# Will this change to a Trainium2 kernel pass its check?

The kernel runs 3 model parts in a row (pythia1b, helium, granmoe) on the 8 cores of one Trainium2 chip. It is written with Tile and Bass and kept as a source tree under src/, which a build step joins into one file. The check builds it, runs it in the instruction-level simulator with the race detector on, and compares the outputs with a reference. The source before the change passes.

## The change

~~~diff
--- a/src/schedule.py
+++ b/src/schedule.py
@@ -43,6 +43,7 @@
     p = k.py
     with Section(k) as s:
         k.stream.run(s, helium_load.gate_up(k, 0))
+        k.stream.run(s, helium_load.gate_up(k, 1))
         scores.emit(k, s)
         up.tiles(k, s, LATE, (0, 1))
         mix.turn(k, s, LATE)
@@ -73,11 +74,9 @@
         up.tiles(k, s, EARLY, (3, 4, 5, 6, 7))
         rows.turn(k, s, p.own[LATE], p.rows[LATE])
 def helium(k):
-    p = k.py
     with Section(k) as s:
         gains = helium_norm.gains(k, s)
         wait(k.nc.sync, gains[8])
-        k.stream.run(s, helium_load.gate_up(k, 1))
         gate.emit(k, s, gains, helium_norm.squares(k, s), range(4))
     with Section(k) as s:
         gate.emit(k, s, None, None, range(4, 7))
@@ -87,8 +86,6 @@
         k.stream.run(s, granmoe_load.projections(k))
         k.stream.run(s, granmoe_load.cache(k, "v"))
         k.stream.run(s, granmoe_load.output(k))
-    k.x.gather_rows(p.all_rows[LATE][:, :, :], p.rows[LATE][:])
-    rows.store(k, k.nc.sync, p.all_rows[LATE], k.outs[0], 192)
     with Section(k) as s:
         helium_down.tiles(k, s, range(8))
     k.x.send(k.he.last_recv[:], k.he.last[:], repeat="R p d t -> S p R d t")
@@ -98,34 +95,36 @@
     k.x.send(k.he.recv_dram[:, :, :, :], k.he.part[:], rearrange="R p (S a) t -> S p R a t")
 def granmoe(k):
     p = k.py
+    k.x.gather_rows(p.all_rows[LATE][:, :, :], p.rows[LATE][:])
     with Section(k) as s:
         down.tiles(k, s, EARLY, EVEN)
     k.x.scatter_parts(p.recv[EARLY][0][:], p.part[EARLY][0][:])
     with Section(k) as s:
+        mark = k.stream.load(s, k.he.recv, k.he.recv[:], k.he.recv_dram[:, :, :, :])
+        s.frees(mark, k.he.recv_dram)
         keys.pairs(k, s, range(12))
-        down.tiles(k, s, EARLY, ODD[:2])
+        down.tiles(k, s, EARLY, ODD[:3])
         h, squared = granmoe_norm.rows(k, s)
-        down.tiles(k, s, EARLY, ODD[2:3])
+        down.tiles(k, s, EARLY, ODD[3:4])
         root = granmoe_norm.root(k, s, squared)
         there = granmoe_project.emit(k, s, h, root)
-        down.tiles(k, s, EARLY, ODD[3:4])
+        down.tiles(k, s, EARLY, ODD[4:5])
         new = granmoe_project.turn(k, s, there)
-        down.tiles(k, s, EARLY, ODD[4:5])
+        down.tiles(k, s, EARLY, ODD[5:6])
         there = granmoe_scores.emit(k, s)
-        down.tiles(k, s, EARLY, ODD[5:7])
-        there = granmoe_mix.turn(k, s, there)
-        down.tiles(k, s, EARLY, ODD[7:8])
+        down.tiles(k, s, EARLY, ODD[6:8])
     k.x.scatter_parts(p.recv[EARLY][1][:], p.part[EARLY][1][:])
     with Section(k) as s:
-        mark = k.stream.load(s, k.he.recv, k.he.recv[:], k.he.recv_dram[:, :, :, :])
-        s.frees(mark, k.he.recv_dram)
+        there = granmoe_mix.turn(k, s, there)
+        marks = [helium_fold.tile(k, s, 0)]
+        there = granmoe_mix.values(k, s, there, new)
+        marks.append(helium_fold.tile(k, s, 1))
+        output.project(k, s, there)
+    k.x.send(k.gr.recv[:], k.gr.part[:], repeat="R p n -> S p R n")
     with Section(k) as s:
-        there = granmoe_mix.values(k, s, there, new)
-        marks = [helium_fold.tile(k, s, j) for j in range(2)]
-        output.project(k, s, there)
         rows.turn(k, s, k.he.own, k.he.rows, *marks)
-    k.x.send(k.gr.recv[:], k.gr.part[:], repeat="R p n -> S p R n")
     k.x.gather_rows(k.he.all_rows[:], k.he.rows[:])
+    rows.store(k, k.nc.sync, p.all_rows[LATE], k.outs[0], 192)
 def ends(k):
     p = k.py
     with Section(k) as s:
~~~

## Review

The change moves the helium gate_up load, the gather of LATE rows, the reload of helium parts and several granmoe steps between sections. This read is to show the current order of the steps in the schedule: which sections and transfers surround each moved line?

~~~text
$ cat -n src/schedule.py | sed -n '1,80p'
1	from src.common import rows, setup
2	from src.common.exchange import Exchange
3	from src.common.kernel import Kernel
4	from src.common.order import Section, wait
5	from src.granmoe import keys, load as granmoe_load, mix as granmoe_mix, norm as granmoe_norm, output, project as granmoe_project
6	from src.granmoe import rotation, scores as granmoe_scores
7	from src.granmoe.plan import Plan as GranmoePlan
8	from src.helium import down as helium_down, fold as helium_fold, gate, load as helium_load, norm as helium_norm
9	from src.helium.plan import Plan as HeliumPlan
10	from src.pythia1b import down, fold, load, mix, norm, project, scores, tables, up
11	from src.pythia1b.config import EARLY, LATE
12	from src.pythia1b.plan import Plan as PythiaPlan
13	EVEN, ODD = range(0, 16, 2), range(1, 16, 2)
14	def run(tc, ins, outs):
15	    k = Kernel(tc, ins, outs)
16	    setup.place(k)
17	    k.py, k.he, k.gr = PythiaPlan(k), HeliumPlan(k), GranmoePlan(k)
18	    targets = [*k.py.recv[LATE], *k.py.recv[EARLY], *k.py.y, k.he.last_recv, k.gr.recv, k.he.all_rows, k.py.all_rows[EARLY]]
19	    drams = [k.he.recv_dram[:, :, :, :], k.py.all_rows[LATE][:, :, :]]
20	    with tc.manual_schedule():
21	        k.x = Exchange(k, [t[:] for t in targets] + drams, 14)
22	        first_rows(k)
23	        attention_and_late_rows(k)
24	        late_exchange(k)
25	        helium(k)
26	        granmoe(k)
27	        ends(k)
28	        k.x.close()
29	    k.arena.close()
30	def first_rows(k):
31	    weights = load.weights(k)
32	    setup.early(k)
33	    with Section(k) as s:
34	        load.rows(k, s)
35	        k.stream.batch(s, k.small[0], k.vectors[0].loads(), k.nc.scalar)
36	        k.stream.batch(s, k.small[1], k.vectors[1].loads() + load.angles(k) + granmoe_load.angles(k), k.nc.sync)
37	        k.stream.run(s, weights)
38	        norm.emit(k, s)
39	    load.residual(k)
40	    project.emit(k)
41	    rotation.emit(k)
42	def attention_and_late_rows(k):
43	    p = k.py
44	    with Section(k) as s:
45	        k.stream.run(s, helium_load.gate_up(k, 0))
46	        scores.emit(k, s)
47	        up.tiles(k, s, LATE, (0, 1))
48	        mix.turn(k, s, LATE)
49	        up.tiles(k, s, LATE, (2,))
50	        mix.values(k, s, LATE)
51	        up.tiles(k, s, LATE, (3,))
52	        mix.turn(k, s, EARLY)
53	        up.tiles(k, s, LATE, (4,))
54	        mix.values(k, s, EARLY)
55	        up.tiles(k, s, LATE, (5, 6, 7))
56	        s.frees(k.mark["scores"], p.q, p.k)
57	    with Section(k) as s:
58	        tables.residual(k, s)
59	    for j, which in enumerate((EVEN, ODD)):
60	        with Section(k) as s:
61	            down.tiles(k, s, LATE, which)
62	        k.x.scatter_parts(p.recv[LATE][j][:], p.part[LATE][j][:])
63	def late_exchange(k):
64	    p = k.py
65	    with Section(k) as s:
66	        up.tiles(k, s, EARLY, (0, 1, 2))
67	        fold.tile(k, s, LATE, 0)
68	    k.x.gather_tiles(p.y[0][:], p.own[LATE][0][:])
69	    with Section(k) as s:
70	        fold.tile(k, s, LATE, 1)
71	    k.x.gather_tiles(p.y[1][:], p.own[LATE][1][:])
72	    with Section(k) as s:
73	        up.tiles(k, s, EARLY, (3, 4, 5, 6, 7))
74	        rows.turn(k, s, p.own[LATE], p.rows[LATE])
75	def helium(k):
76	    p = k.py
77	    with Section(k) as s:
78	        gains = helium_norm.gains(k, s)
79	        wait(k.nc.sync, gains[8])
80	        k.stream.run(s, helium_load.gate_up(k, 1))
~~~

The lines show the order of steps up to line 80: gate_up(k, 1) runs at line 80 in the helium section, behind the wait on gains[8] at line 79. This read asks what follows line 80 in the schedule.

~~~text
$ cat -n src/schedule.py | sed -n '80,141p'
80	        k.stream.run(s, helium_load.gate_up(k, 1))
81	        gate.emit(k, s, gains, helium_norm.squares(k, s), range(4))
82	    with Section(k) as s:
83	        gate.emit(k, s, None, None, range(4, 7))
84	        keys.pad(k, s)
85	        k.stream.run(s, helium_load.down(k))
86	        k.stream.run(s, granmoe_load.cache(k, "k"))
87	        k.stream.run(s, granmoe_load.projections(k))
88	        k.stream.run(s, granmoe_load.cache(k, "v"))
89	        k.stream.run(s, granmoe_load.output(k))
90	    k.x.gather_rows(p.all_rows[LATE][:, :, :], p.rows[LATE][:])
91	    rows.store(k, k.nc.sync, p.all_rows[LATE], k.outs[0], 192)
92	    with Section(k) as s:
93	        helium_down.tiles(k, s, range(8))
94	    k.x.send(k.he.last_recv[:], k.he.last[:], repeat="R p d t -> S p R d t")
95	    with Section(k) as s:
96	        helium_down.tiles(k, s, range(8, 16))
97	        output.zeros(k, s)
98	    k.x.send(k.he.recv_dram[:, :, :, :], k.he.part[:], rearrange="R p (S a) t -> S p R a t")
99	def granmoe(k):
100	    p = k.py
101	    with Section(k) as s:
102	        down.tiles(k, s, EARLY, EVEN)
103	    k.x.scatter_parts(p.recv[EARLY][0][:], p.part[EARLY][0][:])
104	    with Section(k) as s:
105	        keys.pairs(k, s, range(12))
106	        down.tiles(k, s, EARLY, ODD[:2])
107	        h, squared = granmoe_norm.rows(k, s)
108	        down.tiles(k, s, EARLY, ODD[2:3])
109	        root = granmoe_norm.root(k, s, squared)
110	        there = granmoe_project.emit(k, s, h, root)
111	        down.tiles(k, s, EARLY, ODD[3:4])
112	        new = granmoe_project.turn(k, s, there)
113	        down.tiles(k, s, EARLY, ODD[4:5])
114	        there = granmoe_scores.emit(k, s)
115	        down.tiles(k, s, EARLY, ODD[5:7])
116	        there = granmoe_mix.turn(k, s, there)
117	        down.tiles(k, s, EARLY, ODD[7:8])
118	    k.x.scatter_parts(p.recv[EARLY][1][:], p.part[EARLY][1][:])
119	    with Section(k) as s:
120	        mark = k.stream.load(s, k.he.recv, k.he.recv[:], k.he.recv_dram[:, :, :, :])
121	        s.frees(mark, k.he.recv_dram)
122	    with Section(k) as s:
123	        there = granmoe_mix.values(k, s, there, new)
124	        marks = [helium_fold.tile(k, s, j) for j in range(2)]
125	        output.project(k, s, there)
126	        rows.turn(k, s, k.he.own, k.he.rows, *marks)
127	    k.x.send(k.gr.recv[:], k.gr.part[:], repeat="R p n -> S p R n")
128	    k.x.gather_rows(k.he.all_rows[:], k.he.rows[:])
129	def ends(k):
130	    p = k.py
131	    with Section(k) as s:
132	        fold.tile(k, s, EARLY, 0)
133	    with Section(k) as s:
134	        there = fold.tile(k, s, EARLY, 1)
135	        rows.turn(k, s, p.own[EARLY], p.rows[EARLY], there)
136	    k.x.gather_rows(p.all_rows[EARLY][:], p.rows[EARLY][:])
137	    with Section(k) as s:
138	        output.finish(k, s)
139	    k.nc.scalar.dma_start(out=k.outs[2][:, :], in_=k.gr.rows[:])
140	    rows.store(k, k.nc.sync, k.he.all_rows, k.outs[1], 0)
141	    rows.store(k, k.nc.sync, p.all_rows[EARLY], k.outs[0], 0)
~~~

Lines 90 to 141 show the gather of LATE rows and its store before helium down, and the reload of recv_dram at line 120 after the second EARLY scatter. The schedule uses Section, wait, frees and marks. This read asks what each of them orders between engines and sections.

~~~text
$ cat -n src/common/order.py | sed -n '1,52p'
1	class Count:
2	    def __init__(self, tc, name):
3	        self.name, self.sem = name, tc.alloc_semaphore(name)
4	        self.n = 0
5	        self.entry = 0
6	        self.seen = {}
7	    def up(self, inst, after=None, by=1):
8	        if after is not None and after[1] > after[0].entry:
9	            inst.wait_op(after[0].sem, after[1] - after[0].entry, "sem-ge")
10	        inst.then_inc(self.sem, by)
11	        self.n += by
12	        return self, self.n
13	def wait(engine, *marks):
14	    for mark in marks:
15	        if mark is None:
16	            continue
17	        count, value = mark
18	        if value > count.entry and value > count.seen.get(engine, 0):
19	            engine.wait_ge(count.sem, value - count.entry)
20	            count.seen[engine] = value
21	class Section:
22	    def __init__(self, k):
23	        self.k, self.done, self.last, self.constants = k, {}, {}, {}
24	    def __enter__(self):
25	        for count in self.k.counts:
26	            count.entry = count.n
27	            count.seen = {}
28	        self.guard = self.k.tc.tile_critical(done=self.done)
29	        self.guard.__enter__()
30	        self.banks = {}
31	        self.k.section = self
32	        return self
33	    def frees(self, mark, *tensors):
34	        count, value = mark
35	        assert value > count.entry, "a mark from before this section"
36	        for t in tensors:
37	            before = self.last.get((t.name, count.name))
38	            self.last[t.name, count.name] = (count, max(value, before[1] if before else 0), t)
39	    def __exit__(self, *exc):
40	        if exc[0] is None:
41	            for bank in self.banks.values():
42	                if bank.free is not None and bank.free[1] > bank.free[0].entry:
43	                    self.frees(bank.free, bank.tensor)
44	            for count, value, t in self.last.values():
45	                self.done.setdefault((count.sem, value - count.entry), []).append(t[:])
46	            for count in self.k.counts:
47	                if count.n > count.entry:
48	                    self.done.setdefault((count.sem, count.n - count.entry), [])
49	            if self.done:
50	                self.done[next(iter(self.done))].extend(t[:] for t in self.constants.values())
51	            self.k.section = None
52	        return self.guard.__exit__(*exc)
~~~

Marks from before a section are skipped at order.py lines 8 and 18. The schedule calls send, scatter_parts and gather_rows on the exchange. This read asks which semaphores and waits each transfer uses.

~~~text
$ cat -n src/common/exchange.py | sed -n '1,20p'
1	ALL = [list(range(8))]
2	class Exchange:
3	    def __init__(self, k, targets, slots):
4	        self.k = k
5	        self.guard = k.tc.collective(replica_groups=ALL, shared_outs=targets, sems=slots)
6	        self.cc = self.guard.__enter__()
7	        self.slot = 0
8	    def close(self):
9	        self.guard.__exit__(None, None, None)
10	    def send(self, dst, src, **pattern):
11	        sem = self.cc.sems[self.slot]
12	        self.slot += 1
13	        inc = self.cc.remote_dma_broadcast_einops(dst, src, remote_sem=sem, **pattern)
14	        self.cc.wait_inc(sem, inc, acquire=[dst])
15	    def scatter_parts(self, dst, src):
16	        self.send(dst, src, rearrange="R p S t -> S p R t")
17	    def gather_tiles(self, dst, src):
18	        self.send(dst, src, repeat="R p t -> S p R t")
19	    def gather_rows(self, dst, src):
20	        self.send(dst, src, repeat="R p t f -> S p t (R f)")
~~~

This read asks where the pythia tiles lie and in which phases they live.

~~~text
$ cat -n src/pythia1b/plan.py | sed -n '1,39p'
1	from src.common.names import BF, F32, P
2	from src.pythia1b.config import FF_TILES, HALF, K, Q, ROWS
3	class Plan:
4	    def __init__(self, k):
5	        a = k.arena.place
6	        self.w_k = a("early", 0, "w_k", [P, K, 256], BF, (0, 2))
7	        self.w_q = a("early", 8192, "w_q", [P, K, 256], BF, (0, 2))
8	        self.w_v = a("early", 16384, "w_v", [P, K, 256], BF, (0, 2))
9	        self.x = [a("early", 24576 + 4096 * i, f"x{i}", [P, 2048], BF, (0, 1)) for i in range(3)]
10	        self.xt = a("early", 36864, "xt", [P, K, ROWS], BF, (1, 2))
11	        self.ha = a("early", 49152, "ha", [P, K, ROWS], BF, (1, 2))
12	        self.hm = a("hm", 0, "hm", [P, K, ROWS], BF, (1, 6))
13	        self.w_o = a("mlp", 0, "w_o", [P, 2, 2048], BF, (0, 9))
14	        self.w_up = [a("mlp", 8192 * (1 + i), f"w_up{i}", [P, 4, 1024], BF, (0, 6)) for i in range(4)]
15	        self.w_down = [a("mlp", 8192 * (5 + i), f"w_down{i}", [P, 2, 2048], BF, (0, 9)) for i in range(4)]
16	        self.stats = a("att", 5376, "stats", [P, 3, 4, 6], F32, (1, 1))
17	        self.mv = a("att", 5664, "mv", [P, 3, 5], F32, (1, 1))
18	        self.soft = a("const", 1536, "soft", [Q, 4, 4], F32, (3, 4))
19	        self.bias = a("const", 1600, "bias_od", [P, 2], F32, (0, 10))
20	        self.xc = a("att", 0, "xc", [P, 3, 256], BF, (1, 6))
21	        self.angles = [a("att", 1536 + 384 * i, f"angles{i}", [P, 3, 64], BF, (0, 1)) for i in range(2)]
22	        self.xct = a("att", 2304, "xct", [P, 2, ROWS], BF, (0, 10))
23	        self.cos = a("att", 3840, "cos", [64, ROWS], BF, (0, 2))
24	        self.sin = a("att", 4608, "sin", [64, ROWS], BF, (0, 2))
25	        self.k = a("att", 5376, "k", [P, 2, ROWS], BF, (2, 4))
26	        self.q = a("att", 6912, "q", [P, 2, ROWS], BF, (2, 4))
27	        self.v = a("att", 8448, "v", [P, 3, 256], BF, (2, 4))
28	        self.turn = a("att", 9984, "turn", [64, 2, ROWS], F32, (2, 2))
29	        self.p = [a("att", 9984 + 768 * i, f"p{i}", [Q, ROWS], BF, (3, 4)) for i in range(4)]
30	        self.pt = [a("att", 3840, "pt_early", [P, 2, HALF], BF, (4, 4)), a("att", 13056, "pt_late", [P, 3, HALF], BF, (4, 4))]
31	        self.mix = [a("att", 1536, "mix_early", [P, 2, HALF], BF, (4, 9)), a("att", 4608, "mix_late", [P, 2, HALF], BF, (4, 5))]
32	        self.hid = [[a("hid", 3072 * (1 - h) + 384 * f, f"hid{h}{f}", [P, HALF], BF, (4, 5) if h else (6, 9)) for f in range(FF_TILES)] for h in range(2)]
33	        self.part = [[a("part", 3072 * j, f"part{h}{j}", [P, 8, HALF], BF, (5, 6) if h else (9, 10)) for j in range(2)] for h in range(2)]
34	        self.recv = [None, [a("late", 3072 * j, f"recv1{j}", [P, 8, HALF], BF, (0, 6)) for j in range(2)]]
35	        self.recv[0] = [a("late", 3072 * j, f"recv0{j}", [P, 8, HALF], BF, (7, 10)) for j in range(2)]
36	        self.y = [a("late", 6144 + 3072 * j, f"y{j}", [P, 8, HALF], BF, (0, 9)) for j in range(2)]
37	        self.own = [[a("small", 6144 + 768 * (1 - h) + 384 * j, f"own{h}{j}", [P, HALF], BF, (5, 10)) for j in range(2)] for h in range(2)]
38	        self.rows = [a("small", 8448 + 1024 * (1 - h), f"rows{h}", [Q, 2, 256], BF, (6, 10)) for h in range(2)]
39	        self.all_rows = [a("early", 32768, "all_rows0", [Q, 2, 2048], BF, (9, 10)), k.nc.dram_tensor("y0_rows1", [Q, 2, 2048], BF)]
~~~

This read asks where the helium tiles lie, which phases they declare and which tiles share their bytes.

~~~text
$ cat -n src/helium/plan.py | sed -n '1,23p'
1	from src.common.names import BF, F32, P
2	from src.helium.config import FF, K, PARTS, ROWS
3	class Plan:
4	    def __init__(self, k):
5	        a = k.arena.place
6	        self.w_gate = [a("early", at, f"w_gate{i}", [P, K, PARTS[i][1]], BF, (3, 7)) for i, at in enumerate((0, 32768))]
7	        self.w_up = [a("early", at, f"h_w_up{i}", [P, K, PARTS[i][1]], BF, (3, 7)) for i, at in enumerate((16384, 44544))]
8	        self.w_down = [a("mlp", 8192 * (1 + i), f"h_w_down{i}", [P, 2, 2048], BF, (7, 8)) for i in range(3)]
9	        self.w_down.append(a("mlp", 32768, "h_w_down3", [P, 1, 2048], BF, (7, 8)))
10	        self.g = [a("early", 56320 + 768 * i, f"g{i}", [P, ROWS], F32, (7, 7)) for i in range(2)]
11	        self.u = [a("early", 57856 + 768 * i, f"u{i}", [P, ROWS], F32, (7, 7)) for i in range(2)]
12	        self.root = a("early", 59392, "root", [P, ROWS], F32, (7, 7))
13	        self.sq = [a("hm", 9216 + 1536 * i, f"sq{i}", [P, 4, ROWS], BF, (7, 7)) for i in range(2)]
14	        self.h = [a("part", 6144 + 3072 * j, f"h{j}", [P, 8, ROWS], BF, (7, 7)) for j in range(2)]
15	        self.hid = [a("hid", 384 * f, f"h_hid{f}", [P, ROWS], BF, (7, 8)) for f in range(len(FF))]
16	        self.part = a("part", 6144, "h_part", [P, 16, ROWS], BF, (8, 9))
17	        self.recv = a("early", 8192, "h_recv", [P, 8, 2, ROWS], BF, (9, 10))
18	        self.recv_dram = k.nc.dram_tensor("h_recv_dram", [P, 8, 2, ROWS], BF)
19	        self.last = a("small", 11520, "last_part", [P, 8, 24], BF, (8, 9))
20	        self.last_recv = a("small", 0, "last_recv", [P, 8, 8, 24], BF, (0, 9))
21	        self.own = [a("small", 7680 + 384 * j, f"h_own{j}", [P, ROWS], BF, (9, 10)) for j in range(2)]
22	        self.rows = a("small", 10496, "h_rows", [96, 2, 256], BF, (9, 10))
23	        self.all_rows = a("early", 24576, "h_all_rows", [96, 2, 2048], BF, (9, 10))
~~~

Helium plan lines 6 and 7 place w_gate1 and h_w_up1 at early 32768 and 44544 with phases (3, 7). The change also moves granmoe steps across sections. This read asks where the granmoe tiles lie and in which phases they live.

~~~text
$ cat -n src/granmoe/plan.py | sed -n '1,30p'
1	from src.common.names import BF, F32, P
2	from src.granmoe.config import K, KEYS, PAIRS, ROWS
3	class Plan:
4	    def __init__(self, k):
5	        a = k.arena.place
6	        self.w_q = a("tail", 0, "g_w_q", [P, K, P], BF, (0, 9))
7	        self.w_kv = a("tail", 2048, "g_w_kv", [P, K, P], BF, (0, 9))
8	        self.rot = a("tail", 4096, "g_rot", [P, 3, P], BF, (0, 9))
9	        self.sel = a("hid", 0, "g_sel", [P, 2, P], BF, (0, 2))
10	        self.swp = a("hid", 512, "g_swp", [P, 2, P], BF, (0, 2))
11	        self.angles = a("hid", 1024, "g_angles", [P, 2, 32], BF, (0, 2))
12	        self.w_o = a("mlp", 36864, "g_w_o", [P, 2, 1024], BF, (7, 9))
13	        self.keys = [a("hm", 3072 * j, f"g_keys{j}", [P, 24, 64], BF, (7, 8)) for j in range(3)]
14	        self.v = [a("att", 5376 + 3072 * j, f"g_v{j}", [P, 24, 64], BF, (5, 9)) for j in range(3)]
15	        self.kt = a("early", 0, "g_kt", [P, PAIRS, KEYS], BF, (8, 9))
16	        self.y1 = a("early", 14336, "g_y1", [P, K, ROWS], BF, (9, 10))
17	        self.sq = a("early", 14720, "g_sq", [P, K, ROWS], BF, (9, 9))
18	        self.h = a("early", 15104, "g_h", [P, K, ROWS], BF, (9, 9))
19	        self.root = a("early", 15488, "g_root", [P, ROWS], F32, (9, 9))
20	        self.qkv = a("early", 15584, "g_qkv", [P, 2, ROWS], BF, (9, 9))
21	        self.qb = a("early", 15680, "g_qb", [P, PAIRS * 52], BF, (9, 9))
22	        self.vn = a("early", 16928, "g_vn", [ROWS, 64], BF, (9, 9))
23	        self.p = a("early", 17056, "g_p", [48, KEYS], BF, (9, 9))
24	        self.pt = a("early", 17728, "g_pt", [P, 3, 48], BF, (9, 9))
25	        self.mix = a("early", 18016, "g_mix", [P, 2, ROWS], BF, (9, 9))
26	        self.y2 = a("early", 18112, "g_y2", [P, K, ROWS], BF, (10, 10))
27	        self.rows = a("early", 18496, "g_rows", [ROWS, 1024], BF, (10, 10))
28	        self.soft = a("early", 20544, "g_soft", [48, 4], F32, (9, 9))
29	        self.part = a("small", 11904, "g_part", [P, 192], BF, (9, 10))
30	        self.recv = a("small", 3072, "g_recv", [P, 8, 192], BF, (0, 10))
~~~

The load of gate_up(k, 1) loses its place beside gate.emit. This read asks which waits gate.emit has for the weights and which lines consume them.

~~~text
$ cat -n src/helium/gate.py | sed -n '1,37p'
1	from src.common.names import ACT, ALU, P
2	from src.common.order import wait
3	from src.helium.config import FF, K, ROWS
4	def half(k, s, bank, w, f, at, marks=None):
5	    nc, p, n = k.nc, k.he, FF[f]
6	    wait(nc.tensor, bank.free)
7	    order = [2 * r + j for j in range(2) for r in range(8)]
8	    for i, c in enumerate(order):
9	        wait(nc.tensor, marks and marks[i])
10	        inst = nc.tensor.matmul(bank.f[0:n, at:at + ROWS], lhsT=w[f // 4][:, c, f % 4 * P:f % 4 * P + n], rhs=p.h[c % 2][:, c // 2, :], start=i == 0, stop=i == K - 1)
11	    return k.pe.up(inst)
12	def finish(k, s, bank, f, up, root):
13	    nc, p, n = k.nc, k.he, FF[f]
14	    g, u = p.g[f % 2], p.u[f % 2]
15	    wait(nc.vector, up, root, k.mark.get(("g", f % 2)))
16	    a = k.dve.up(nc.vector.tensor_tensor(out=g[0:n], in0=bank.f[0:n, 0:ROWS], in1=p.root[0:n], op=ALU.mult))
17	    wait(nc.scalar, a)
18	    b = k.act.up(nc.scalar.activation(out=g[0:n], in_=g[0:n], func=ACT.Silu))
19	    bank.free = k.dve.up(nc.vector.tensor_tensor(out=u[0:n], in0=bank.f[0:n, ROWS:2 * ROWS], in1=p.root[0:n], op=ALU.mult))
20	    wait(nc.vector, b, bank.free)
21	    there = k.dve.up(nc.vector.tensor_tensor(out=p.hid[f][0:n], in0=g[0:n], in1=u[0:n], op=ALU.mult))
22	    k.mark["g", f % 2] = there
23	    s.frees(there, p.hid[f], g, u, p.root)
24	    s.frees(b, g)
25	def emit(k, s, gains, squares, which):
26	    p = k.he
27	    for f in which:
28	        bank = k.banks.next(s)
29	        half(k, s, bank, p.w_gate, f, 0, gains if f == 0 else None)
30	        if f == 0:
31	            next(squares), next(squares)
32	        up = half(k, s, bank, p.w_up, f, ROWS)
33	        if f == 0:
34	            next(squares), next(squares)
35	            k.mark["root"] = next(squares)
36	        finish(k, s, bank, f, up, k.mark["root"])
37	    s.frees(up, p.w_gate[f // 4], p.w_up[f // 4], *p.h)
~~~

gate.py line 10 uses part 1 weights for f of 4 or more. mix.turn of granmoe reads g_p in a later section after the change. This read asks whether scores lists g_p as freed.

~~~text
$ cat -n src/granmoe/scores.py | sed -n '1,11p'
1	from src.common import matmul, softmax
2	from src.granmoe.config import KEYS, PAIRS
3	def emit(k, s, *marks):
4	    p = k.gr
5	    bank = k.banks.next(s)
6	    out = bank.f[0:48, 0:KEYS]
7	    done = matmul.group(k, bank, out, [(p.qb[:, 48 * i:48 * i + 48], p.kt[:, i, :]) for i in range(PAIRS)], *marks)
8	    there = softmax.rows(k, bank, done, out, p.p[:], p.soft)
9	    s.frees(done, p.qb, p.kt)
10	    s.frees(there, p.p, p.soft)
11	    return there
~~~

scores.py line 10 frees g_p. Which lines in all of src touch xt, ha, x, all_rows, recv_dram, vn, new and plain(, and which free them?

~~~text
$ grep -rnE '\b(xt|ha|recv_dram|vn|new|x)\b|plain\(|all_rows' src
src/schedule.py:18:    targets = [*k.py.recv[LATE], *k.py.recv[EARLY], *k.py.y, k.he.last_recv, k.gr.recv, k.he.all_rows, k.py.all_rows[EARLY]]
src/schedule.py:19:    drams = [k.he.recv_dram[:, :, :, :], k.py.all_rows[LATE][:, :, :]]
src/schedule.py:21:        k.x = Exchange(k, [t[:] for t in targets] + drams, 14)
src/schedule.py:28:        k.x.close()
src/schedule.py:62:        k.x.scatter_parts(p.recv[LATE][j][:], p.part[LATE][j][:])
src/schedule.py:68:    k.x.gather_tiles(p.y[0][:], p.own[LATE][0][:])
src/schedule.py:71:    k.x.gather_tiles(p.y[1][:], p.own[LATE][1][:])
src/schedule.py:90:    k.x.gather_rows(p.all_rows[LATE][:, :, :], p.rows[LATE][:])
src/schedule.py:91:    rows.store(k, k.nc.sync, p.all_rows[LATE], k.outs[0], 192)
src/schedule.py:94:    k.x.send(k.he.last_recv[:], k.he.last[:], repeat="R p d t -> S p R d t")
src/schedule.py:98:    k.x.send(k.he.recv_dram[:, :, :, :], k.he.part[:], rearrange="R p (S a) t -> S p R a t")
src/schedule.py:103:    k.x.scatter_parts(p.recv[EARLY][0][:], p.part[EARLY][0][:])
src/schedule.py:112:        new = granmoe_project.turn(k, s, there)
src/schedule.py:118:    k.x.scatter_parts(p.recv[EARLY][1][:], p.part[EARLY][1][:])
src/schedule.py:120:        mark = k.stream.load(s, k.he.recv, k.he.recv[:], k.he.recv_dram[:, :, :, :])
src/schedule.py:121:        s.frees(mark, k.he.recv_dram)
src/schedule.py:123:        there = granmoe_mix.values(k, s, there, new)
src/schedule.py:127:    k.x.send(k.gr.recv[:], k.gr.part[:], repeat="R p n -> S p R n")
src/schedule.py:128:    k.x.gather_rows(k.he.all_rows[:], k.he.rows[:])
src/schedule.py:136:    k.x.gather_rows(p.all_rows[EARLY][:], p.rows[EARLY][:])
src/schedule.py:140:    rows.store(k, k.nc.sync, k.he.all_rows, k.outs[1], 0)
src/schedule.py:141:    rows.store(k, k.nc.sync, p.all_rows[EARLY], k.outs[0], 0)
src/common/banks.py:17:    def plain(self):
src/common/rows.py:12:def store(k, queue, all_rows, out, first):
src/common/rows.py:13:    queue.dma_start(out=out[first:first + 2 * Q, :].rearrange("(t p) f -> p t f", p=Q), in_=all_rows[:, :, :])
src/pythia1b/norm.py:5:    wait(k.nc.vector, k.mark["x", i])
src/pythia1b/norm.py:6:    k.mark["stats"] = k.dve.up(k.nc.vector.bn_stats(out=k.py.stats[:, i, c, :], in_=k.py.x[i][:, 512 * c:512 * c + 512]))
src/pythia1b/norm.py:22:    return k.act.up(nc.scalar.activation(out=p.x[i][:], in_=p.x[i][:], func=ACT.Identity, bias=p.mv[:, i, 4:5], scale=p.mv[:, i, 3:4]))
src/pythia1b/norm.py:27:    pairs = [(bank.b[:, c * P:(c + 1) * P], p.x[i][:, first(c):first(c) + 509:4]) for c in range(8)]
src/pythia1b/norm.py:29:    evacuate.copy(k, reader, bank, done, p.xt[:, 8 * h:8 * h + 8, i * P:(i + 1) * P], bank.b.rearrange("p (c t) -> p c t", c=8))
src/pythia1b/norm.py:30:    s.frees(bank.free, p.xt)
src/pythia1b/norm.py:31:    s.frees(done, p.x[i])
src/pythia1b/norm.py:34:    half = p.x[i][:, 1024 * h:1024 * h + 1024]
src/pythia1b/project.py:9:        return k.act.up(engine.activation(out=out[:, c, :], in_=p.xt[:, c, :], func=ACT.Identity, bias=k.col(bias, c), scale=k.col(gain, c)))
src/pythia1b/project.py:10:    return k.dve.up(nc.vector.tensor_scalar(out=out[:, c, :], in0=p.xt[:, c, :], scalar1=k.col(gain, c), scalar2=k.col(bias, c), op0=ALU.mult, op1=ALU.add))
src/pythia1b/project.py:18:        inst = nc.tensor.matmul(bank.f[:, 0:ROWS], lhsT=w[:, c, m * P:(m + 1) * P], rhs=p.ha[:, c, :], start=c == 0, stop=c == K - 1)
src/pythia1b/project.py:29:    pairs = [(p.ha[:, c, i * P:(i + 1) * P], p.w_v[:, c, :]) for c in range(K)]
src/pythia1b/project.py:38:        ready = [affine(k, p.ha, "pythia1b_g_a", "pythia1b_b_a", c, k.nc.scalar if c % 3 == 2 else k.nc.vector) for c in range(K)]
src/pythia1b/project.py:54:        s.frees(hm, p.xt, p.hm)
src/pythia1b/project.py:55:        s.frees(ready[14], p.xt)
(93 lines in all)
~~~

This read asks which waits and frees the pythia projections carry for ha and xt, two of the tiles under the bytes of part 1 weights.

~~~text
$ cat -n src/pythia1b/project.py | sed -n '1,64p'
1	from src.common import evacuate, matmul
2	from src.common.names import ACT, ALU, P
3	from src.common.order import Section, wait
4	from src.pythia1b import rotary, tables
5	from src.pythia1b.config import K, ROWS, SCALE
6	def affine(k, out, gain, bias, c, engine=None):
7	    nc, p = k.nc, k.py
8	    if engine is nc.scalar:
9	        return k.act.up(engine.activation(out=out[:, c, :], in_=p.xt[:, c, :], func=ACT.Identity, bias=k.col(bias, c), scale=k.col(gain, c)))
10	    return k.dve.up(nc.vector.tensor_scalar(out=out[:, c, :], in0=p.xt[:, c, :], scalar1=k.col(gain, c), scalar2=k.col(bias, c), op0=ALU.mult, op1=ALU.add))
11	def side(k, s, name, m, marks=None):
12	    nc, p = k.nc, k.py
13	    w, out = (p.w_k, p.k) if name == "k" else (p.w_q, p.q)
14	    bank = k.banks.next(s)
15	    wait(nc.tensor, bank.free)
16	    for c in range(K):
17	        wait(nc.tensor, marks and marks[c])
18	        inst = nc.tensor.matmul(bank.f[:, 0:ROWS], lhsT=w[:, c, m * P:(m + 1) * P], rhs=p.ha[:, c, :], start=c == 0, stop=c == K - 1)
19	    done = k.pe.up(inst)
20	    column = k.col("pythia1b_b_" + name, m)
21	    if name == "k":
22	        evacuate.add_column(k, nc.scalar, bank, done, out[:, m, :], bank.f[:, 0:ROWS], column)
23	    else:
24	        evacuate.add_then_scale(k, bank, done, out[:, m, :], bank.f[:, 0:ROWS], column, SCALE)
25	    return done, bank.free
26	def values(k, s, i):
27	    nc, p = k.nc, k.py
28	    bank = k.banks.next(s)
29	    pairs = [(p.ha[:, c, i * P:(i + 1) * P], p.w_v[:, c, :]) for c in range(K)]
30	    done = matmul.group(k, bank, bank.f[:, 0:256], pairs)
31	    return done, evacuate.copy(k, nc.scalar, bank, done, p.v[:, i, :], bank.f[:, 0:256])
32	def emit(k):
33	    p = k.py
34	    with Section(k) as s:
35	        there = k.vectors[0].turn(s)
36	        wait(k.nc.vector, there)
37	        wait(k.nc.scalar, there)
38	        ready = [affine(k, p.ha, "pythia1b_g_a", "pythia1b_b_a", c, k.nc.scalar if c % 3 == 2 else k.nc.vector) for c in range(K)]
39	        there = k.vectors[1].turn(s)
40	        wait(k.nc.vector, there)
41	        wait(k.nc.scalar, there)
42	        for c in range(K):
43	            hm = affine(k, p.hm, "pythia1b_g_m", "pythia1b_b_m", c)
44	        _, k0 = side(k, s, "k", 0, ready)
45	        done_k, k1 = side(k, s, "k", 1)
46	        wait(k.nc.vector, tables.angles(k, s))
47	        _, q0 = side(k, s, "q", 0)
48	        turned_k = rotary.turn(k, s, p.k, k0)
49	        done_q, q1 = side(k, s, "q", 1)
50	        values(k, s, 0)
51	        turned_q = rotary.turn(k, s, p.q, q0)
52	        values(k, s, 1)
53	        done, there = values(k, s, 2)
54	        s.frees(hm, p.xt, p.hm)
55	        s.frees(ready[14], p.xt)
56	        s.frees(done, p.ha, p.w_v)
57	        s.frees(done_k, p.w_k)
58	        s.frees(done_q, p.w_q)
59	        s.frees(k1, p.k)
60	        s.frees(turned_k, p.k)
61	        s.frees(turned_q, p.q, p.cos, p.sin, p.turn)
62	        s.frees(q1, p.q)
63	        s.frees(there, p.v)
64	        s.frees(done, k.swap)
~~~

project.py lines 54 to 56 free xt and ha at their last DVE, ACT and PE marks. granmoe_project.turn yields new, which mix.values waits for and which now crosses a section edge as before. This read asks which tiles project frees, and which queue or lane it uses.

~~~text
$ cat -n src/granmoe/project.py | sed -n '1,46p'
1	from src.common import matmul
2	from src.common.names import ALU
3	from src.common.order import wait
4	from src.granmoe.config import K, PAIRS, ROWS
5	def emit(k, s, h, root):
6	    nc, p = k.nc, k.gr
7	    bank = k.banks.next(s)
8	    for i, w in enumerate((p.w_q, p.w_kv)):
9	        done = matmul.group(k, bank, bank.f[:, ROWS * i:ROWS * (i + 1)], [(w[:, c, :], p.h[:, c, :]) for c in range(K)], h)
10	    wait(nc.vector, done, root)
11	    factors = p.root[:].unsqueeze(1).to_broadcast([128, 2, ROWS])
12	    bank.free = k.dve.up(nc.vector.tensor_tensor(out=p.qkv[:], in0=bank.f[:, 0:2 * ROWS].rearrange("p (i b) -> p i b", i=2), in1=factors, op=ALU.mult))
13	    s.frees(done, p.h, p.w_q, p.w_kv)
14	    s.frees(bank.free, p.root, p.qkv)
15	    return bank.free
16	def turn(k, s, there):
17	    nc, p = k.nc, k.gr
18	    bank = k.banks.next(s)
19	    wait(nc.tensor, bank.free, there)
20	    for g in range(2):
21	        nc.tensor.matmul(bank.f[:, ROWS * g:ROWS * (g + 1)], lhsT=p.rot[:, g, :], rhs=p.qkv[:, 0, :], start=True, stop=True)
22	    done = k.pe.up(nc.tensor.matmul(bank.f[:, 2 * ROWS:3 * ROWS], lhsT=p.rot[0:64, 2, :], rhs=p.qkv[0:64, 1, :], start=True, stop=True))
23	    vbank = k.banks.next(s)
24	    wait(nc.tensor, vbank.free)
25	    vdone = k.pe.up(nc.tensor.transpose(vbank.b[0:ROWS, 0:64], p.qkv[64:128, 1, :], k.use(k.ident)[64:128, 64:128]))
26	    wait(nc.scalar, vdone)
27	    vbank.free = k.act.up(nc.scalar.copy(out=p.vn[:], in_=vbank.b[0:ROWS, 0:64]))
28	    wait(nc.sync, vbank.free)
29	    new = k.stream.load(s, p.v[2], p.v[2][64:65, :, :], p.vn[:])
30	    copies = ((nc.vector, nc.vector.tensor_copy, k.dve), (nc.scalar, nc.scalar.copy, k.act))
31	    marks = []
32	    for d, (engine, copy, count) in enumerate(copies):
33	        r = slice(64 * d, 64 * d + 64)
34	        wait(engine, done, k.mark["qb0"])
35	        src = bank.f[r, 0:2 * ROWS].rearrange("p (g b d) -> p b g d", g=2, d=2)[:, :, :, d]
36	        count.up(copy(out=p.qb[r].rearrange("p (b c) -> p b c", c=52)[:, :, 2 * d:2 * d + 2], in_=src))
37	        src = bank.f[r, 2 * ROWS:3 * ROWS].rearrange("p (b d) -> p b d", d=2)[:, :, d]
38	        marks.append(count.up(copy(out=p.kt[r, :, 320], in_=src)))
39	        s.frees(marks[-1], p.qb, p.kt)
40	    wait(nc.tensor, *marks)
41	    bank.free = marks[1]
42	    s.frees(done, p.rot, p.qkv)
43	    s.frees(vdone, p.qkv)
44	    s.frees(vbank.free, p.vn)
45	    s.frees(new, p.vn)
46	    return new
~~~

granmoe/project.py lines 28 to 29 put a sync wait and a lane load in the section where the recv_dram load now stands ahead. The lines read did not show keys.py, matmul.py or softmax.py bodies. What does the check give for the changed kernel?

## Verdict

1. The change moves the gate_up part 1 load into the attention section, the LATE gather and its store later, the recv_dram reload into the ODD section, mix.turn out of it, and rows.turn into its own section.
2. Bytes: w_gate1 and h_w_up1 (early 32768 and 44544) lie over x2, xt and ha. Those end by phase 2, and project.py lines 54 to 56 and norm.py line 31 free them, so the section edge orders the load. Part 1 is read from f 4 on, in a later section.
3. h_recv (early 8192, 6144 bytes) ends at 14336, where g_y1 starts; the arena phases are unchanged.
4. LATE rows: rows1 (small 8448) lives to phase 10, its target is DRAM of its own, and the store follows the gather.
5. g_p is freed at scores.py line 10 before mix.turn.
6. Sync queue: the reload stands ahead of the vn load (project.py line 29). It waits for the send traced before it, so no cycle was found. This weighs most.
7. Open: matmul.py, softmax.py and keys.py were not read; likely they wait for bank.free.

Forecast: passes.

## The check

~~~text
tile_stack_pythia1b_helium_granmoe.py: 48 modules, 1287 lines
Relative error of output 0 in the simulator: 4.121e-03
Relative error of output 1 in the simulator: 4.894e-03
Relative error of output 2 in the simulator: 5.015e-03
1 passed
~~~

## What the pass rests on

The check passed, with relative errors 4.121e-03, 4.894e-03 and 5.015e-03, and it does not show why. mix.turn and mix.values now share a section, so the mark there is no longer from before it. Does the helium fold between them make PE wait for DVE?

~~~text
$ cat -n src/common/fold.py | sed -n '1,3p'
1	from src.common import matmul
2	def parts(k, bank, out, parts_, *marks):
3	    return matmul.group(k, bank, out, [(k.use(k.ident)[:], part) for part in parts_], *marks)
~~~

This read asks which waits a matmul group puts on PE and whether they could cover the DVE copies into g_pt.

~~~text
$ cat -n src/common/matmul.py | sed -n '1,8p'
1	from src.common.order import wait
2	def group(k, bank, out, pairs, *marks):
3	    nc = k.nc
4	    wait(nc.tensor, bank.free, *marks)
5	    last = len(pairs) - 1
6	    for i, (left, right) in enumerate(pairs):
7	        inst = nc.tensor.matmul(out, lhsT=left, rhs=right, start=i == 0, stop=i == last)
8	    return k.pe.up(inst)
~~~

src/common/fold.py line 3 and src/common/matmul.py line 4 show that the fold waits on PE for bank.free and passed marks; helium fold line 8 passes none. So no DVE wait of this section was seen between turn and values besides there. What does the check give without it?

The section edge used to order the DVE copies of mix.turn into g_pt (src/granmoe/mix.py lines 11 and 12) before the PE matmuls of mix.values (line 23), and the mark there came from before the section. The change puts both steps into one section, so the mark there in line 19 is what orders them. The fold between them passes no mark of this section to PE. Without the mark PE should read g_pt unordered with the DVE writes, a data race.

~~~diff
--- a/src/granmoe/mix.py
+++ b/src/granmoe/mix.py
@@ -16,7 +16,7 @@
 def values(k, s, there, new):
     nc, p = k.nc, k.gr
     bank = k.banks.next(s)
-    wait(nc.tensor, bank.free, there, new)
+    wait(nc.tensor, bank.free, new)
     for i in range(PAIRS):
         for j, n in TILES:
             v = p.v[j][0:n, 2 * i:2 * i + 2, :].rearrange("p b e -> p (b e)")
~~~

Data race: the race detector likely raises RaceCondition on g_pt, between a DVE copy of mix.turn and a PE matmul of mix.values. The build should still succeed.

~~~text
tile_stack_pythia1b_helium_granmoe.py: 48 modules, 1287 lines
E   concourse.bass_interp.WorkerRaceCondition: Worker process crashed during simulation: 2 (exit code 1), 3 (exit code 1), 4 (exit code 1), 5 (exit code 1), 6 (exit code 1), 7 (exit code 1), 8 (exit code 1)
E   Worker 2 raised bass_rust.RaceCondition: Single-core race (core 1)
E   READ(timed_kernel/g_pt_230) without proper synchronization with prior op WRITE(timed_kernel/g_pt_230) which is DVE instruction #182, but this READ is only synchronized with DVE instructions through #180.
E   Prior Instruction I-2467 : DVE TensorCopy wait:S[dve]>=173 out=[dt.bfloat16@timed_kernel/g_pt_230_set:[[144, 128], [1, 96]]] in=[dt.bfloat16@bank7_set:[[1024, 128], [1, 96]]]  update:S[dve]++1 layer=timed_kernel
E   Current Instruction I-2479 :  PE Matmult wait:S[act]>=87 out=[dt.float32@bank1_set:[[512, 128], [1, 4]]] in=[dt.bfloat16@timed_kernel/g_pt_230_set:[[144, 128], [1, 4]], dt.bfloat16@timed_kernel/g_v0_218_set:[[1536, 128], [1, 128]]] start_tensor_calc=True stop_tensor_calc=False tile_size=(128, 128) tile_position=(0, 0)  layer=timed_kernel
E   Prior WRITE AP: PhysicalAccessPattern(ap=[[144, 128], [1, 96]], offset=0, dtype=dt.bfloat16, dynamic_ap_info=None, memref='timed_kernel/g_pt_230', memsetref='timed_kernel/g_pt_230_set', shape_register=None, bass_ap=None)
E   Current READ AP: PhysicalAccessPattern(ap=[[144, 128], [1, 4]], offset=0, dtype=dt.bfloat16, dynamic_ap_info=None, memref='timed_kernel/g_pt_230', memsetref='timed_kernel/g_pt_230_set', shape_register=None, bass_ap=None)
E   Shadow view of prior WRITE:1531
E   Shadow view of current READ:1539
E   Prior Instruction Traceback:
E     File "test_sim_stack_pythia1b_helium_granmoe.py", line 1161, in test_tile_stack_pythia1b_helium_granmoe
E       _rtest()
E     File "test_sim_stack_pythia1b_helium_granmoe.py", line 867, in test_tile_stack_pythia1b_helium_granmoe
E       _ret = tile_stack_pythia1b_helium_granmoe_kernel(tc, ins, outs)
E     File "src/main.py:15, in tile_stack_pythia1b_helium_granmoe_kernel
E       schedule__run(tc, ins, outs)
E     File "src/schedule.py:26, in schedule__run
E       schedule__granmoe(k)
E     File "src/schedule.py:118, in schedule__granmoe
E       there = granmoe_mix__turn(k, s, there)
E     File "src/granmoe/mix.py:11, in granmoe_mix__turn
E       common_evacuate__copy(k, nc.vector, bank, done, p.pt[:, 0:2, :], bank.b[:, 0:96])
E     File "src/common/evacuate.py:8, in common_evacuate__copy
E       bank.free = k.dve.up(engine.tensor_copy(out=out, in_=in_))
E   Current Instruction Traceback:
E     File "test_sim_stack_pythia1b_helium_granmoe.py", line 1161, in test_tile_stack_pythia1b_helium_granmoe
E       _rtest()
E     File "test_sim_stack_pythia1b_helium_granmoe.py", line 867, in test_tile_stack_pythia1b_helium_granmoe
E       _ret = tile_stack_pythia1b_helium_granmoe_kernel(tc, ins, outs)
E     File "src/main.py:15, in tile_stack_pythia1b_helium_granmoe_kernel
E       schedule__run(tc, ins, outs)
E     File "src/schedule.py:26, in schedule__run
E       schedule__granmoe(k)
E     File "src/schedule.py:120, in schedule__granmoe
E       there = granmoe_mix__values(k, s, there, new)
E     File "src/granmoe/mix.py:23, in granmoe_mix__values
E       inst = nc.tensor.matmul(bank.f[:, 4 * i:4 * i + 4], lhsT=v, rhs=p.pt[0:n, j, 4 * i:4 * i + 4], start=j == 0, stop=j == 2)
E   caused by RuntimeError: in instruction I-2479: OpDebugInfo(OpDebugInfoData { op_name: None, tensorizer_id: None, filename: Some("tile_stack_pythia1b_helium_granmoe.py"), lineno: Some(513), bass_funcname: Some("granmoe_mix__values"), kernel_name: Some("test_tile_stack_pythia1b_helium_granmoe:timed_kernel"), 
E   (The other workers' errors are in this exception's `raised`, and on stderr.)
1 failed
~~~

## Why

The changed kernel passed, as the verdict said. In src/schedule.py the change puts mix.turn and mix.values of granmoe into one section; before it, a section edge lay between them. A DVE copy writes g_pt from src/granmoe/mix.py line 11, and a PE matmul reads it at line 23. The mark there in the wait at line 19 now orders the two. Without it the second run failed with RaceCondition on g_pt: the PE read was synchronized with DVE only through #180, while the copy was #182. The runs do not isolate the other moves.

In these versions the PE reads of g_pt held where a section edge or the wait on there stood between them and the DVE copies, and failed where neither did.

Read before the verdict: src/schedule.py:1-80, src/schedule.py:80-141, src/common/order.py:1-52, src/common/exchange.py:1-20, src/pythia1b/plan.py:1-39, src/helium/plan.py:1-23, src/granmoe/plan.py:1-30, src/helium/gate.py:1-37, src/granmoe/scores.py:1-11, src/pythia1b/project.py:1-64, src/granmoe/project.py:1-46.
